# Will this change to a Trainium2 kernel pass its check?

The kernel runs 3 model parts in a row (switch, bloom560, glmedge) on the 8 cores of one Trainium2 chip. It is written with Tile and Bass and kept as a source tree under src/, which a build step joins into one file. The check builds it, runs it in the instruction-level simulator with the race detector on, and compares the outputs with a reference. The source before the change passes.

## The change

~~~diff
--- a/src/bloom560/attention.py
+++ b/src/bloom560/attention.py
@@ -47,8 +47,9 @@
         self.t["terms", self.x] = dve(v.tensor_tensor(a.cc2[:, h, own, 1], a.negm2[:, h, own], a.cc2[:, h, own, 0], op=ALU.subtract))
     def rows(self):
         k, a, nc = self.k, self.k.a, self.k.nc
+        s, out = self.slot()
+        warm(k, out[:, 0:512], 2)
         k.dve.wait(nc.tensor, self.t["terms", self.x])
-        s, out = self.slot()
         for i in self.tiles:
             last = nc.tensor.matmul(out[0:2, 128 * (i % 4) : 128 * (i % 4) + 128], a.cc2[:, self.h, i, :], a.ident[:], start=True, stop=True)
         k.pe.wait(nc.scalar, k.pe(last))
@@ -62,11 +63,12 @@
         t["s2"] += 1
         lo = max(128 * j, 512 * c)
         n = 512 * c + 512 - lo
+        if s >= 2:
+            k.act.wait(nc.tensor, t["exp", s - 2])
         if j == 0:
             self.wait_for(TURNED)
+            warm(k, 4 + s % 2, 2)
             k.act.wait(nc.tensor, t["rows", self.x])
-        if s >= 2:
-            k.act.wait(nc.tensor, t["exp", s - 2])
         out, diagonal = a.bank(4 + s % 2)[:, 0:n], 128 * j >= 512 * c
         last = nc.tensor.matmul(out, self.key[:, 128 * j : 128 * j + 128], self.q[:, lo : lo + n], start=True, stop=not diagonal)
         if diagonal:
@@ -134,13 +136,13 @@
     one.project(K)
     one.project(Q)
     one.project(V)
-    idle = lambda bank: (lambda: warm(k, bank, 1))
-    beside(phases[0], None, steps={0: idle(7), 1: idle(7), 2: idle(7), 3: one.turn}, ahead=phases[1])
+    idle = lambda: warm(k, 7, 1)
+    beside(phases[0], None, steps={0: idle, 1: idle, 2: idle, 3: one.turn}, ahead=phases[1])
     def keys():
         two.project(K, one.ticks[K])
         k.pe.wait(k.nc.sync, k.pe.n)
         loads()
-    beside(phases[1], phases[0], steps={i: idle(7) for i in range(4)}, tail=(keys, lambda: two.project(Q, one.ticks[V])))
+    beside(phases[1], phases[0], steps={i: idle for i in range(4)}, tail=(keys, lambda: two.project(Q, one.ticks[V])))
     free = lambda: [(k.act, t["sent", 0])]
     beside(phases[2], phases[1], steps={1: lambda: two.project(V, free()), 2: two.turn}, ahead=phases[3])
     beside(phases[3], phases[2])
--- a/src/common/warm.py
+++ b/src/common/warm.py
@@ -1,4 +1,5 @@
 def warm(k, bank, n):
+    out = k.a.bank(bank) if isinstance(bank, int) else bank
     for _ in range(n):
-        k.nc.tensor.matmul(k.a.bank(bank), k.a.zeros[:, 0:128], k.a.zeros[:], start=True, stop=True)
+        k.nc.tensor.matmul(out, k.a.zeros[:, 0:128], k.a.zeros[:], start=True, stop=True)
 
~~~

## Review

Nothing has been printed yet beyond the diff, which moves the slot() call and adds warm matmuls in rows() and in weigh() of src/bloom560/attention.py. This look opens that file from its start: what does slot() wait for, which bank does it return, and what stands around the two moved waits?

~~~text
$ cat -n src/bloom560/attention.py | sed -n '1,80p'
1	from src.bloom560.qkv import K, Q, TURNED, V, Projection
2	from src.common.arena import BF
3	from src.common.kernel import ACTF, ALU
4	from src.common.warm import warm
5	PHASES = ((0, 0), (1, 0), (0, 1), (1, 1))
6	SLOTS = 4
7	ALL = (slice(0, 128), slice(2, 130))
8	OWN = (slice(0, 64), slice(63, 127))
9	SUM = (64, 127)
10	class Phase:
11	    def __init__(self, k, x, t, projections):
12	        self.k, self.x, self.t, self.projections, self.scored = k, x, t, projections, []
13	        self.h, self.c = PHASES[x]
14	        self.q, self.key = (k.a.qb2, k.a.kb2) if self.h else (k.a.qa2, k.a.ka2)
15	        self.tiles, self.keys = range(4 * self.c, 4 * self.c + 4), range(4 * self.c + 4)
16	    def wait_for(self, *what):
17	        for projection in self.projections[: self.c + 1]:
18	            for m in what:
19	                for counter, tick in projection.ticks[m]:
20	                    counter.wait(self.k.nc.tensor, tick)
21	    def slot(self):
22	        s = self.t["s1"]
23	        self.t["s1"] += 1
24	        if ("read", s - 2) in self.t:
25	            counter, tick = self.t["read", s - 2]
26	            counter.wait(self.k.nc.tensor, tick)
27	        return s, self.k.a.bank(2 * (s % 2), 2)
28	    def score(self, i):
29	        k, a, nc = self.k, self.k.a, self.k.nc
30	        if not self.scored:
31	            self.wait_for(Q, K)
32	        self.scored.append(i)
33	        n, (s, out) = 128 * i + 128, self.slot()
34	        for x in range(0, n, 512):
35	            last = nc.tensor.matmul(out[:, x : min(n, x + 512)], self.q[:, 128 * i : 128 * i + 128], self.key[:, x : min(n, x + 512)], start=True, stop=True)
36	        k.pe.wait(nc.vector, k.pe(last))
37	        self.t["read", s] = k.dve, k.dve(nc.vector.tensor_tensor_reduce(
38	            out=out[:, 0:n], in0=out[:, 0:n], in1=a.alibi2[:, self.h, 1024 - n : 1024], scale=-1.0, scalar=3.0e38,
39	            op0=ALU.add, op1=ALU.min, accum_out=a.negm2[:, self.h, i : i + 1],
40	        ))
41	    def terms(self):
42	        a, v, h, dve = self.k.a, self.k.nc.vector, self.h, self.k.dve
43	        own = slice(self.tiles[0], self.tiles[-1] + 1)
44	        dve.wait(v, dve.n)
45	        dve.wait(v, dve(v.tensor_tensor(a.negm2[:, h, own], a.negm2[:, h, own], a.slr2[:, h, own], op=ALU.subtract)))
46	        dve.wait(v, dve(v.tensor_copy(a.cc2[:, h, own, 0], a.negm2[:, h, own])))
47	        self.t["terms", self.x] = dve(v.tensor_tensor(a.cc2[:, h, own, 1], a.negm2[:, h, own], a.cc2[:, h, own, 0], op=ALU.subtract))
48	    def rows(self):
49	        k, a, nc = self.k, self.k.a, self.k.nc
50	        k.dve.wait(nc.tensor, self.t["terms", self.x])
51	        s, out = self.slot()
52	        for i in self.tiles:
53	            last = nc.tensor.matmul(out[0:2, 128 * (i % 4) : 128 * (i % 4) + 128], a.cc2[:, self.h, i, :], a.ident[:], start=True, stop=True)
54	        k.pe.wait(nc.scalar, k.pe(last))
55	        at = 0 if self.h else 64
56	        tick = k.act(nc.scalar.copy(self.q[at : at + 2, 512 * self.c : 512 * self.c + 512], out[0:2, 0:512]))
57	        self.t["read", s] = k.act, tick
58	        self.t["rows", self.x] = tick
59	    def weigh(self, j):
60	        k, a, nc, t, c = self.k, self.k.a, self.k.nc, self.t, self.c
61	        s = t["s2"]
62	        t["s2"] += 1
63	        lo = max(128 * j, 512 * c)
64	        n = 512 * c + 512 - lo
65	        if j == 0:
66	            self.wait_for(TURNED)
67	            k.act.wait(nc.tensor, t["rows", self.x])
68	        if s >= 2:
69	            k.act.wait(nc.tensor, t["exp", s - 2])
70	        out, diagonal = a.bank(4 + s % 2)[:, 0:n], 128 * j >= 512 * c
71	        last = nc.tensor.matmul(out, self.key[:, 128 * j : 128 * j + 128], self.q[:, lo : lo + n], start=True, stop=not diagonal)
72	        if diagonal:
73	            last = nc.tensor.matmul(out[:, 0:128], a.ident[:], a.future[:], start=False, stop=True)
74	        k.pe.wait(nc.scalar, k.pe(last))
75	        if s >= SLOTS:
76	            k.pe.wait(nc.scalar, t["mix", s - SLOTS])
77	        t["exp", s] = k.act(nc.scalar.activation(a.pt2[:, s % SLOTS, 0:n], out, ACTF.Exp, bias=a.slr2[:, self.h, j : j + 1]))
78	        self.t[self.x, j] = s
79	    def mix(self, j):
80	        k, a, nc, t, c = self.k, self.k.a, self.k.nc, self.t, self.c
~~~

slot() waits for the reader stored under ("read", s - 2) and returns the two banks from 2 * (s % 2); weigh(), lines 59-78, uses bank 4 + s % 2. This look continues below line 78, where the diff's hunk in the driver lies: in which order do mix(), beside() and the phases issue rows(), weigh(), project() and turn()?

~~~text
$ cat -n src/bloom560/attention.py | sed -n '79,158p'
79	    def mix(self, j):
80	        k, a, nc, t, c = self.k, self.k.a, self.k.nc, self.t, self.c
81	        s, first = t[self.x, j], max(j, 4 * c)
82	        if j == 0 and self.x >= 2:
83	            k.act.wait(nc.tensor, t["sent", self.x - 2])
84	        k.act.wait(nc.tensor, t["exp", s])
85	        for i in range(first, 4 * c + 4):
86	            out = a.bank(6 + self.x % 2)[:, 128 * (i - 4 * c) : 128 * (i - 4 * c) + 128]
87	            p = a.pt2[:, s % SLOTS, 128 * (i - first) : 128 * (i - first) + 128]
88	            last = nc.tensor.matmul(out, p, a.v2[:, j, ALL[self.h]], start=j == 0 and i == first, stop=i == j, skip_group_check=True)
89	        t["mix", s] = t["mixed", self.x] = k.pe(last)
90	    def finish(self):
91	        k, a, nc, v, dve, bank = self.k, self.k.a, self.k.nc, self.k.nc.vector, self.k.dve, 6 + self.x % 2
92	        out = a.bank(bank).rearrange("p (u e) -> p u e", u=4)
93	        k.pe.wait(v, self.t["mixed", self.x])
94	        dve.wait(v, dve(v.reciprocal(a.rec2[:, 0:4], out[:, :, SUM[self.h]])))
95	        dve.wait(nc.tensor, dve(v.tensor_tensor(a.nat2[:], out[:, :, OWN[self.h]], a.rec2[:, 0:4].unsqueeze(2).broadcast_to([128, 4, 64]), op=ALU.mult)))
96	        turned = a.bank(bank, dtype=BF)[0:64, 0:512]
97	        for u in range(4):
98	            last = nc.tensor.transpose(turned[:, 128 * u : 128 * u + 128], a.nat2[:, u, :], a.ident[:])
99	        k.pe.wait(nc.scalar, k.pe(last))
100	        mix = a.mix2[64 * self.h : 64 * self.h + 64, :, 64 * self.c : 64 * self.c + 64].rearrange("p s (b j) -> p b s j", b=2)
101	        self.t["sent", self.x] = k.act(nc.scalar.copy(mix, turned.rearrange("p (b s j) -> p b s j", b=2, s=8)))
102	def beside(one, two, steps={}, tail=(), ahead=None):
103	    todo = [] if two is None else list(two.keys)
104	    behind = None
105	    for i in range(4):
106	        if one is not None and one.tiles[i] not in one.scored:
107	            one.score(one.tiles[i])
108	        for _ in range(-(-len(todo) // (4 - i))):
109	            j = todo.pop(0)
110	            two.weigh(j)
111	            if behind is not None:
112	                two.mix(behind)
113	            behind = j
114	        if i in steps:
115	            steps[i]()
116	    if one is not None:
117	        one.terms()
118	    if ahead is not None:
119	        ahead.score(ahead.tiles[0])
120	    if tail:
121	        tail[0]()
122	    if two is not None:
123	        two.mix(behind)
124	    if one is not None:
125	        one.rows()
126	    if tail:
127	        tail[1]()
128	    if two is not None:
129	        two.finish()
130	def attention(k, loads):
131	    t = {"s1": 0, "s2": 0}
132	    one, two = Projection(k, 0, (0, 1, 3, 5)), Projection(k, 1, (3, 1, 6, 6))
133	    phases = [Phase(k, x, t, (one, two)) for x in range(4)]
134	    one.project(K)
135	    one.project(Q)
136	    one.project(V)
137	    idle = lambda bank: (lambda: warm(k, bank, 1))
138	    beside(phases[0], None, steps={0: idle(7), 1: idle(7), 2: idle(7), 3: one.turn}, ahead=phases[1])
139	    def keys():
140	        two.project(K, one.ticks[K])
141	        k.pe.wait(k.nc.sync, k.pe.n)
142	        loads()
143	    beside(phases[1], phases[0], steps={i: idle(7) for i in range(4)}, tail=(keys, lambda: two.project(Q, one.ticks[V])))
144	    free = lambda: [(k.act, t["sent", 0])]
145	    beside(phases[2], phases[1], steps={1: lambda: two.project(V, free()), 2: two.turn}, ahead=phases[3])
146	    beside(phases[3], phases[2])
147	    beside(None, phases[3])
~~~

The diff lets warm() in src/common/warm.py take either an integer or a tile view, and src/bloom560/attention.py imports it at line 4. This look searches the whole of src/ for warm, bank and zeros: who calls warm, and where is zeros named?

~~~text
$ grep -rnE 'warm\(|bank\(|zeros|def bank' src
src/bloom560/sections.py:12:        pe="ps comb back_in ident z2 zeros",
src/bloom560/sections.py:16:        warm(k, 6, 6)
src/bloom560/sections.py:23:        pe="ps ident wqkv2 zall2_0 zall2_1 vt2 qa2 qb2 ka2 kb2 cc2 future pt2 v2 nat2 zeros",
src/bloom560/sections.py:33:        warm(k, 3, 16)
src/bloom560/sections.py:39:        pe="ps zeros ones brow2 ident y0b got2 wo2 z3 h3t hid2 y1b odd3h " + " ".join(f"wd2_{i}" for i in range(8)),
src/bloom560/sections.py:45:        warm(k, 2, 12)
src/bloom560/mlp.py:9:        bank = a.bank(3 + g % 4)
src/bloom560/front.py:17:        zt = a.bank(2 + i, dtype=BF)[:, 0:384]
src/bloom560/outproj.py:37:        zt = a.bank(bank, dtype=BF)
src/bloom560/attention.py:27:        return s, self.k.a.bank(2 * (s % 2), 2)
src/bloom560/attention.py:70:        out, diagonal = a.bank(4 + s % 2)[:, 0:n], 128 * j >= 512 * c
src/bloom560/attention.py:86:            out = a.bank(6 + self.x % 2)[:, 128 * (i - 4 * c) : 128 * (i - 4 * c) + 128]
src/bloom560/attention.py:92:        out = a.bank(bank).rearrange("p (u e) -> p u e", u=4)
src/bloom560/attention.py:96:        turned = a.bank(bank, dtype=BF)[0:64, 0:512]
src/bloom560/attention.py:137:    idle = lambda bank: (lambda: warm(k, bank, 1))
src/bloom560/prepare.py:50:    pe.wait(v, pe(columns.turn(k, a.bank(7))))
src/bloom560/prepare.py:51:    cols = dve(v.tensor_copy(a.cols[:], a.bank(7).bitcast(BF)[:, 0 : columns.NT]))
src/bloom560/prepare.py:54:        out = a.bank(7)[:, m : m + 1]
src/bloom560/prepare.py:62:    dve.wait(v, dve(v.tensor_tensor(a.bias2[:, 0:3], a.bank(7)[:, 0:3], a.cols[:, at : at + 3], op=ALU.add)))
src/bloom560/load.py:3:def load_qkv(k, zeros):
src/bloom560/load.py:5:    k.pool.wait(k.nc.sync, zeros)
src/bloom560/qkv.py:13:        cols, bank, head_a, head_b = slice(512 * c, 512 * c + 512), a.bank(self.banks[m]), slice(0, 64), slice(64, 128)
src/bloom560/qkv.py:26:        vt = a.bank(self.banks[TURNED], dtype=BF)[:, 0:512]
src/switch/experts.py:8:        outs = {t: a.bank(bank)[:, 256 * (t % 2) : 256 * (t % 2) + SLOTS] for t in tiles}
src/switch/experts.py:25:        out, cols = a.bank((5, 6, 4, 7)[m % 4]), slice(128 * m, 128 * m + 128)
src/switch/experts.py:37:def down(k, hid, zeros):
src/switch/experts.py:39:    k.pool.wait(nc.tensor, zeros)
src/switch/experts.py:42:        first, second = a.bank(low)[:, 0 : hi - lo], a.bank(high)[:, 0 : hi - lo]
src/switch/experts.py:61:            out = a.bank(banks[h])[:, (hi - lo) * h * (lo > 0) : (hi - lo) * (h * (lo > 0) + 1)]
src/switch/experts.py:69:            k.act(nc.scalar.copy(a.back[:, :, lo:hi], a.bank(3).rearrange("p (h f) -> p h f", h=2)))
src/switch/fallback.py:9:    turned = a.bank(2, dtype=BF)[:, 0:768]
src/switch/fallback.py:20:        cols, out = slice(128 * m, 128 * m + 128), a.bank(3)
src/switch/sections.py:12:        pe="ps ident zeros x1all h1t r1h r1l w_qkv qa1 qb1 k1 p1 pt1 v1 nat1 flip",
src/switch/sections.py:21:            zeros = k.pool(nc.gpsimd.memset(tile[:], 0.0))
src/switch/sections.py:40:        warm(k, 0, 4)
src/switch/sections.py:54:        k.pool.wait(nc.vector, zeros)
src/switch/sections.py:63:        attention.attention(k, {"ready": ready, "zeros": zeros, "bias": got_b})
src/switch/sections.py:71:        pe="ps ident selg compact xo got1 wo1 sel h1 rhl zeros below mown mexp ones mall blocks nrowb",
src/switch/sections.py:76:        warm(k, 6, 8)
src/switch/sections.py:85:        pe="ps sent_in compact hc w_e_gate w_e_up hid1 w_e_down expand eo zeros ident vrows wraw2 ba2 wext2 bx2",
(81 lines in all)
~~~

beside() issues score, weigh, mix and the step in its loop, then terms, the ahead score, tail[0], the last mix, rows, tail[1] and finish, and line 132 gives the projections banks (0, 1, 3, 5) and (3, 1, 6, 6). Projection, imported from src/bloom560/qkv.py at line 1, uses those banks. Which engine reads each projection bank, and which tick is recorded under K, Q, V and TURNED?

~~~text
$ cat -n src/bloom560/qkv.py | sed -n '1,50p'
1	from src.bloom560.config import KIN
2	from src.common.arena import BF
3	from src.common.kernel import ACTF, ALU, chain
4	Q, K, V, TURNED = range(4)
5	class Projection:
6	    def __init__(self, k, c, banks):
7	        self.k, self.c, self.banks, self.ticks = k, c, banks, {}
8	    def project(self, m, free=()):
9	        k, a, c, nc, v, s = self.k, self.k.a, self.c, self.k.nc, self.k.nc.vector, self.k.nc.scalar
10	        z = (a.zall2_1 if c else a.zall2_0)[:].rearrange("p r k (b j) -> p k b r j", b=2)
11	        for counter, tick in free:
12	            counter.wait(nc.tensor, tick)
13	        cols, bank, head_a, head_b = slice(512 * c, 512 * c + 512), a.bank(self.banks[m]), slice(0, 64), slice(64, 128)
14	        k.pe.wait(s, k.pe(chain(nc, bank.rearrange("p (b r j) -> p b r j", b=2, r=8), ((a.wqkv2[:, i, m, :], z[:, i, :, :, :]) for i in range(KIN)))))
15	        if m == V:
16	            self.ticks[V] = [(k.act, k.act(s.activation(a.vt2[:, cols], bank, ACTF.Identity, bias=a.bias2[:, 2:3])))]
17	            return
18	        k.pe.wait(v, k.pe.n)
19	        tile_a, tile_b, scale, bias_a = (a.ka2, a.kb2, 1.0, a.bias2[:, 1:2]) if m == K else (a.qa2, a.qb2, 0.125, a.bias2[:, 3:4])
20	        one = k.act(s.activation(tile_a[head_a, cols], bank[head_a, :], ACTF.Identity, bias=bias_a[head_a, :], scale=scale))
21	        two = k.dve(v.tensor_scalar(tile_b[head_b, cols], bank[head_b, :], a.bias2[head_b, m : m + 1], scale, op0=ALU.add, op1=ALU.mult))
22	        self.ticks[m] = [(k.act, one), (k.dve, two)]
23	    def turn(self):
24	        k, a, c, nc = self.k, self.k.a, self.c, self.k.nc
25	        k.act.wait(nc.tensor, self.ticks[V][0][1])
26	        vt = a.bank(self.banks[TURNED], dtype=BF)[:, 0:512]
27	        for i in range(4):
28	            last = nc.tensor.transpose(vt[:, 128 * i : 128 * i + 128], a.vt2[:, 512 * c + 128 * i : 512 * c + 128 * i + 128], a.ident[:])
29	        k.pe.wait(nc.scalar, k.pe(last))
30	        out = a.v2[:, 4 * c : 4 * c + 4, :].rearrange("p i (h e) -> p i h e", h=2)[:, :, :, 0:64]
31	        self.ticks[TURNED] = [(k.act, k.act(nc.scalar.copy(out, vt.rearrange("p (i h e) -> p i h e", i=4, h=2))))]
~~~

The grep named src/bloom560/sections.py lines 12-45 with a pe tile list holding zeros and ps for the attention section at line 23. This look opens that section: which engines are declared for the tiles?

~~~text
$ cat -n src/bloom560/sections.py | sed -n '1,60p'
1	from src.bloom560 import attention, front, load, mlp, outproj, prepare
2	from src.common.norm import LN_EXP
3	from src.common.order import finished, section
4	from src.common.warm import warm
5	from src.glmedge import front as glm_front
6	from src.glmedge import load as glm_load
7	from src.glmedge import mlp as glm_mlp
8	from src.switch import combine
9	def begin(k):
10	    with section(
11	        k, "bloom_norm",
12	        pe="ps comb back_in ident z2 zeros",
13	        act="ps y0b mv2 z2t",
14	        dve="y0b st2 mv2 z2 qa2 qb2 ka2 kb2 v2",
15	    ):
16	        warm(k, 6, 6)
17	        front.norm(k, *combine.combine(k))
18	        finished(k, k.dve, "z2t", "ps")
19	        prepare.pad(k)
20	def attend(k):
21	    with section(
22	        k, "bloom_attention",
23	        pe="ps ident wqkv2 zall2_0 zall2_1 vt2 qa2 qb2 ka2 kb2 cc2 future pt2 v2 nat2 zeros",
24	        act="ps bias2 qa2 ka2 qb2 vt2 v2 slr2 pt2 mix2",
25	        dve="ps bias2 qb2 kb2 alibi2 negm2 slr2 cc2 rec2 nat2",
26	        pool="strip3 odd3",
27	    ):
28	        glm_front.constants(k)
29	        def loads():
30	            load.load_up(k, (2, 7))
31	            load.load_row_biases(k)
32	            load.load_down(k, range(5))
33	        warm(k, 3, 16)
34	        attention.attention(k, loads)
35	def feed(k):
36	    nc = k.nc
37	    with section(
38	        k, "bloom_mlp",
39	        pe="ps zeros ones brow2 ident y0b got2 wo2 z3 h3t hid2 y1b odd3h " + " ".join(f"wd2_{i}" for i in range(8)),
40	        act="ps mv2 shift2 z3 h3t gm2f bm2f hid2 cols r3",
41	        dve="st2 mv2 shift2 z3 h3t gm2f bm2f junk3 r3 odd3 odd3r odd3h strip3 own3 g3 g3f w3u",
42	    ):
43	        late = load.load_down(k, (5, 6, 7))
44	        gain = glm_load.load_gain(k)
45	        warm(k, 2, 12)
46	        ticks = outproj.project(k)
47	        k.pe.wait(nc.sync, ticks[1])
48	        loaded = glm_load.load_gate_up(k) | {"g": gain}
49	        ready = outproj.norm(k, ticks)
50	        glm_front.own_rows(k)
51	        gelu = mlp.up(k, ready)
52	        finished(k, k.pe, *(f"wu2_{i}" for i in range(8)))
53	        k.pe.wait(nc.sync, k.pe.n)
54	        glm_load.load_down(k)
55	        nc.scalar.preload_act_table_set(LN_EXP)
56	        glm_mlp.fold(k, loaded, "gate", range(8))
57	        glm_mlp.fold(k, loaded, "up", range(4))
58	        done = mlp.down(k, gelu, late)
59	        glm_front.turn(k, *glm_front.round_rows(k, done))
60	        finished(k, k.dve, "x4own", "ps", "w3g")
~~~

The first grep stopped at 40 lines of 81 and printed no definition of bank, although warm() and slot() both call it. This look searches src/common for def lines: where are bank(), the counters' wait() and the call that increments them defined, and in which file does a name zeros get its memory?

~~~text
$ grep -rnE 'def |zeros' src/common
src/common/norm.py:3:def rstd(nc, out, var, eps):
src/common/norm.py:6:def mean_square(nc, engine, junk, x, n, out):
src/common/norm.py:12:def ln_stats(nc, stats, mv, chunks, eps):
src/common/warm.py:1:def warm(k, bank, n):
src/common/warm.py:3:        k.nc.tensor.matmul(k.a.bank(bank), k.a.zeros[:, 0:128], k.a.zeros[:], start=True, stop=True)
src/common/arena.py:9:def nbytes(free, dtype):
src/common/arena.py:15:    def __init__(self, tc, *plans):
src/common/arena.py:26:    def bank(self, b, n=1, dtype=F32):
src/common/arena.py:29:def stack(base, *items, end=BYTES):
src/common/stream.py:3:    def __init__(self, tc):
src/common/stream.py:7:    def reset(self):
src/common/stream.py:9:    def load(self, tensor, out, in_):
src/common/stream.py:19:def landed(engine, *tickets):
src/common/order.py:3:    def __init__(self, tc, name, engine):
src/common/order.py:6:    def __call__(self, ins, by=1):
src/common/order.py:10:    def wait(self, engine, tick):
src/common/order.py:14:    def reset(self):
src/common/order.py:16:def finished(k, counter, *names):
src/common/order.py:19:def section(k, name, **uses):
src/common/constants.py:15:    ("zeros", [512], BF),
src/common/constants.py:17:ALL = "ident flip future below blocks ones zeros count pos16 row16 counti"
src/common/constants.py:18:def build(k):
src/common/constants.py:20:    def ramp(tile, fill, compare, pattern, base=0, step=1):
src/common/constants.py:24:    for tile in (a.flip, a.future, a.below, a.blocks, a.zeros):
src/common/constants.py:39:def build_rows(k, late):
src/common/columns.py:7:def direct(k, tile, name, n, first=0, rows=128):
src/common/columns.py:10:def load_turned(k):
src/common/columns.py:13:def turn(k, out):
src/common/columns.py:15:def turned(a, name, i=0):
src/common/exchange.py:5:def exchange(k, parts, **pattern):
src/common/exchange.py:11:def on_rank0(k, work):
src/common/exchange.py:15:def to_rank0(k, tile, every, place):
src/common/exchange.py:28:def rows_to_rank0(k, tile, every, out):
src/common/exchange.py:34:    def store():
src/common/exchange.py:40:def columns_to_rank0(k, tile, every, out):
src/common/exchange.py:42:    def store():
src/common/kernel.py:8:    def __init__(self, tc, ins, outs, arena):
src/common/kernel.py:16:    def find_index(self):
src/common/kernel.py:19:def src(ap, offset, *dims):
src/common/kernel.py:21:def chain(nc, out, pairs):
~~~

src/bloom560/qkv.py shows act and DVE reads of banks 0, 1, 3, 5 and 6, with ticks stored at lines 16, 22 and 31; sections.py line 23 names zeros and ps for the tensor engine, but does not show where zeros is written. src/common/order.py holds the wait of the moved lines: is it a threshold, and what order do section() and finished() enforce at the edges for ps and zeros?

~~~text
$ cat -n src/common/order.py | sed -n '1,50p'
1	from contextlib import contextmanager
2	class Counter:
3	    def __init__(self, tc, name, engine):
4	        self.sem, self.engine, self.n = tc.alloc_semaphore(name), engine, 0
5	        self.seen = {}
6	    def __call__(self, ins, by=1):
7	        ins.then_inc(self.sem, by)
8	        self.n += by
9	        return self.n
10	    def wait(self, engine, tick):
11	        if tick > self.seen.get(engine, 0):
12	            engine.wait_ge(self.sem, tick)
13	            self.seen[engine] = tick
14	    def reset(self):
15	        self.n, self.seen = 0, {}
16	def finished(k, counter, *names):
17	    k.early.setdefault((counter.sem, counter.n), []).extend(getattr(k.a, x)[:] for x in names)
18	@contextmanager
19	def section(k, name, **uses):
20	    counters = dict(pe=k.pe, act=k.act, dve=k.dve, pool=k.pool)
21	    for c in counters.values():
22	        c.reset()
23	    k.stream.reset()
24	    k.early, done = {}, {}
25	    with k.tc.tile_critical(name=name, done=done):
26	        yield
27	        for which, names in uses.items():
28	            c = counters[which]
29	            assert c.n, (name, which)
30	            done.setdefault((c.sem, c.n), []).extend(getattr(k.a, x)[:] for x in names.split())
31	        for key, tensors in (*k.early.items(), *k.stream.done.items()):
32	            done.setdefault(key, []).extend(tensors)
~~~

The def grep put bank() at src/common/arena.py line 26 and zeros, as 512 BF elements, in src/common/constants.py line 15. Most of the new warms read zeros after loads() of line 142, where no earlier warm of this section stood. How does arena.py map a bank number to PSUM bytes, and how are SBUF tiles such as zeros placed by stack()?

~~~text
$ cat -n src/common/arena.py | sed -n '1,50p'
1	from concourse import mybir
2	BF, F32, I32 = mybir.dt.bfloat16, mybir.dt.float32, mybir.dt.int32
3	SIZE = {BF: 2, F32: 4, I32: 4}
4	BYTES = 210_944
5	W0 = 0
6	WD2, WU2, WO2, WQ2 = 0, 65_536, 131_072, 147_456
7	A0 = 158_208
8	C0 = 206_848
9	def nbytes(free, dtype):
10	    n = SIZE[dtype]
11	    for x in free:
12	        n *= x
13	    return n
14	class Arena:
15	    def __init__(self, tc, *plans):
16	        nc = tc.nc
17	        nc.alloc_sbuf_tensor("arena", [128, BYTES], mybir.dt.uint8)
18	        base = nc.sbuf_base - BYTES
19	        self.plan = {}
20	        for plan in plans:
21	            for name, (offset, free, dtype) in plan.items():
22	                assert name not in self.plan and offset % 32 == 0 and offset + nbytes(free, dtype) <= BYTES, name
23	                self.plan[name] = (offset, free, dtype)
24	                setattr(self, name, nc.alloc_sbuf_tensor_at(name, [128, *free], dtype, offset=base + offset))
25	        self.ps = nc.alloc_psum_tensor("ps", [128, 4096], F32)
26	    def bank(self, b, n=1, dtype=F32):
27	        view = self.ps[:, 512 * b : 512 * (b + n)]
28	        return view if dtype == F32 else view.bitcast(dtype)
29	def stack(base, *items, end=BYTES):
30	    plan, at = {}, base
31	    for name, free, dtype in items:
32	        plan[name] = (at, free, dtype)
33	        at += -(-nbytes(free, dtype) // 32) * 32
34	    assert at <= end, (items[-1][0], at, end)
35	    return plan
~~~

The listing of src/bloom560/sections.py printed glm_front.constants(k) at line 28, ahead of the first warm of that section, and arena placement is not yet shown for zeros. This look searches src for stack( calls, the constants plan and def constants: which file fixes the base address of zeros and its neighbours?

~~~text
$ grep -rnE 'stack\(|constants|CONST|wqkv2"|wu2_|wd2_' src
src/main.py:2:from src.common import constants
src/main.py:27:    arena = Arena(tc, constants.PLAN, switch_plan.PLAN, switch_plan.ROUTE, switch_plan.FALLBACK, bloom_plan.PLAN, glm_plan.PLAN)
src/bloom560/sections.py:28:        glm_front.constants(k)
src/bloom560/sections.py:39:        pe="ps zeros ones brow2 ident y0b got2 wo2 z3 h3t hid2 y1b odd3h " + " ".join(f"wd2_{i}" for i in range(8)),
src/bloom560/sections.py:52:        finished(k, k.pe, *(f"wu2_{i}" for i in range(8)))
src/bloom560/mlp.py:16:                w = getattr(a, f"wu2_{t}")
src/bloom560/mlp.py:32:            w = getattr(a, f"wd2_{m // 4}")
src/bloom560/plan.py:3:    **{f"wd2_{c}": (WD2 + 8192 * c, [4, 1024], BF) for c in range(8)},
src/bloom560/plan.py:4:    **{f"wu2_{c}": (WU2 + 8192 * c, [4096], BF) for c in range(8)},
src/bloom560/plan.py:5:    **stack(WO2, ("wo2", [8, 1024], BF)),
src/bloom560/plan.py:6:    **stack(WQ2, ("wraw2", [3, 6, 128], BF), ("wqkv2", [6, 3, 128], BF), end=A0),
src/bloom560/plan.py:7:    **stack(WU2 + 16_384, ("wext2", [3, 6, 128], BF), end=WU2 + 21_504),
src/bloom560/plan.py:8:    **stack(W0 + 57_344, ("alibi2", [2, 1024], F32), end=WU2),
src/bloom560/plan.py:9:    **stack(
src/bloom560/plan.py:14:    **stack(A0 + 22_016, ("zall2_0", [8, 6, 64], BF), ("zall2_1", [8, 6, 64], BF), ("mix2", [8, 128], BF), ("got2", [8, 128], BF)),
src/bloom560/plan.py:15:    **stack(A0 + 22_016, ("hid2", [32, 128], BF), ("h3t", [8, 128], BF), ("z3", [1024], BF)),
src/bloom560/plan.py:16:    **stack(A0 + 38_944, ("y1b", [1024], BF), ("brow2", [2, 1024], BF), end=A0 + 45_088),
src/bloom560/plan.py:17:    **stack(
src/bloom560/load.py:28:        tile = getattr(k.a, f"wu2_{c}")
src/bloom560/load.py:32:    tiles = {c: getattr(k.a, f"wd2_{c}") for c in chunks}
src/switch/sections.py:3:from src.common import columns, constants
src/switch/sections.py:15:        pool=constants.ALL + " gx2 bx2 wext2 r1 r1h r1l v1 mix1 qa1 qb1",
src/switch/sections.py:18:        early, late = constants.build(k)
src/switch/sections.py:66:        constants.build_rows(k, late)
src/switch/sections.py:86:        act="ps gm1f hc relu1 eo wraw2 ga2f wqkv2",
src/switch/plan.py:6:    **stack(E0, ("w_e_gate", [6, 1536], BF), ("w_e_up", [6, 1536], BF), ("w_e_down", [12, 768], BF), end=WU2),
src/switch/plan.py:7:    **stack(N0, ("w_raw", [3, 6, 192], BF), ("w_qkv", [6, 3, 128], BF), ("wo1", [8, 768], BF), end=WU2 + 65_536),
src/switch/plan.py:8:    **stack(WU2 + 28_672, ("xo", [768], BF)),
src/switch/plan.py:9:    **stack(WU2 + 30_720, ("bias_a", [1920], BF), ("bias_b", [1408], BF), end=N0),
src/switch/plan.py:10:    **stack(A0, ("x1all", [8, 768], BF), ("h1t", [6, 1024], BF)),
src/switch/plan.py:11:    **stack(WU2 + 24_576, ("rb1", [1024], F32)),
src/switch/plan.py:12:    **stack(A0, ("s1", [2, 1024], F32), ("p1", [2, 1024], BF), ("pt1", [2, 1024], BF), ("nat1", [4, 64], BF)),
src/switch/plan.py:13:    **stack(A0 + 24_576, ("qa1", [1024], BF), ("k1", [1024], BF), ("v1", [8, 2, 65], BF), ("qb1", [512], BF), ("mix1", [8, 128], BF), ("got1", [8, 128], BF)),
src/switch/plan.py:14:    **stack(
src/switch/plan.py:19:    **stack(WU2 + 21_504, ("junk_v", [768], BF), ("junk_s", [768], BF)),
src/switch/plan.py:20:    **stack(
src/switch/plan.py:25:    **stack(
src/switch/plan.py:30:FALLBACK = stack(
src/switch/plan.py:35:ROUTE = stack(
src/common/arena.py:29:def stack(base, *items, end=BYTES):
(50 lines in all)
~~~

Order.py lines 10-13 make each wait a threshold with a per-engine record, and lines 24-32 attach ps and zeros to the last pe tick; arena.py line 27 gives 512 columns per bank. The base of zeros is still not shown; constants.PLAN stands in src/common/constants.py. Where does it lie relative to C0, and which engine fills it?

~~~text
$ cat -n src/common/constants.py | sed -n '1,40p'
1	from src.common.arena import BF, C0, F32, stack
2	from src.common.columns import NT
3	from src.common.kernel import ALU
4	PLAN = stack(
5	    C0,
6	    ("vrows", [128], BF),
7	    ("cols", [NT], F32),
8	    ("ga1", [6], BF), ("gm1", [6], BF), ("ga1f", [6], F32), ("gm1f", [6], F32),
9	    ("ident", [128], BF),
10	    ("flip", [128], BF),
11	    ("future", [128], BF),
12	    ("below", [128], BF),
13	    ("blocks", [128], BF),
14	    ("ones", [128], BF),
15	    ("zeros", [512], BF),
16	)
17	ALL = "ident flip future below blocks ones zeros count pos16 row16 counti"
18	def build(k):
19	    a, g, pool = k.a, k.nc.gpsimd, k.pool
20	    def ramp(tile, fill, compare, pattern, base=0, step=1):
21	        g.affine_select(out=tile[:], in_=tile[:], pattern=pattern, compare_op=compare, fill=fill, base=base, channel_multiplier=step)
22	    pool.wait(g, pool(g.memset(a.ident[:], 0.0)))
23	    ramp(a.ident, 1.0, ALU.not_equal, [[-1, 128]])
24	    for tile in (a.flip, a.future, a.below, a.blocks, a.zeros):
25	        g.memset(tile[:], 0.0)
26	    early = pool(g.memset(a.ones[:], 1.0))
27	    pool.wait(g, early)
28	    ramp(a.flip, 1.0, ALU.not_equal, [[1, 128]], base=-127)
29	    ramp(a.future, -1.0e30, ALU.is_ge, [[1, 128]], step=-1)
30	    ramp(a.below, 1.0, ALU.is_ge, [[-1, 128]])
31	    ramp(a.blocks, 0.0625, ALU.is_ge, [[-16, 8], [0, 16]])
32	    g.iota(a.counti[:, 0:192], pattern=[[1, 192]], base=0, channel_multiplier=0)
33	    pool.wait(g, pool(g.iota(a.counti[:, 192:256], pattern=[[1, 64]], base=128, channel_multiplier=0)))
34	    pool.wait(g, pool(g.tensor_copy(a.count[:], a.counti[:])))
35	    pool.wait(g, pool(g.iota(a.counti[:, 0:32], pattern=[[16, 2], [1, 16]], base=0, channel_multiplier=0)))
36	    pool.wait(g, pool(g.tensor_copy(a.pos16[:].rearrange("p a j -> p (a j)"), a.counti[:, 0:32])))
37	    late = pool(g.iota(a.counti[:, 0:1], pattern=[[0, 1]], base=0, channel_multiplier=1))
38	    return early, late
39	def build_rows(k, late):
40	    a, v, dve = k.a, k.nc.vector, k.dve
~~~

src/main.py line 27 joins the plans, and plan.py lines 3-17 of src/bloom560 place wd2, wu2 and others, but the tiles of lines 9-13 and 17 onwards and their bounds were not printed. Most of the new zeros reads come after loads(). Does any tile of this plan, such as those that load_row_biases may fill, have an end that can reach the constants?

~~~text
$ cat -n src/bloom560/plan.py | sed -n '1,40p'
1	from src.common.arena import A0, BF, F32, W0, WD2, WO2, WQ2, WU2, stack
2	PLAN = {
3	    **{f"wd2_{c}": (WD2 + 8192 * c, [4, 1024], BF) for c in range(8)},
4	    **{f"wu2_{c}": (WU2 + 8192 * c, [4096], BF) for c in range(8)},
5	    **stack(WO2, ("wo2", [8, 1024], BF)),
6	    **stack(WQ2, ("wraw2", [3, 6, 128], BF), ("wqkv2", [6, 3, 128], BF), end=A0),
7	    **stack(WU2 + 16_384, ("wext2", [3, 6, 128], BF), end=WU2 + 21_504),
8	    **stack(W0 + 57_344, ("alibi2", [2, 1024], F32), end=WU2),
9	    **stack(
10	        A0,
11	        ("y0b", [768], BF), ("z2", [768], BF), ("z2t", [2, 6, 64], BF), ("qa2", [1024], BF), ("ka2", [1024], BF), ("qb2", [1024], BF), ("kb2", [1024], BF),
12	        ("vt2", [1024], BF), ("v2", [8, 130], BF), ("pt2", [4, 512], BF), ("nat2", [4, 64], BF), end=A0 + 22_016,
13	    ),
14	    **stack(A0 + 22_016, ("zall2_0", [8, 6, 64], BF), ("zall2_1", [8, 6, 64], BF), ("mix2", [8, 128], BF), ("got2", [8, 128], BF)),
15	    **stack(A0 + 22_016, ("hid2", [32, 128], BF), ("h3t", [8, 128], BF), ("z3", [1024], BF)),
16	    **stack(A0 + 38_944, ("y1b", [1024], BF), ("brow2", [2, 1024], BF), end=A0 + 45_088),
17	    **stack(
18	        A0 + 47_136,
19	        ("slope2", [2], BF), ("ga2", [6], BF), ("ba2", [6], BF), ("gx2", [6], BF), ("bx2", [6], BF), ("ga2f", [6], F32), ("gx2f", [6], F32),
20	        ("gm2", [8], BF), ("bm2", [8], BF), ("gm2f", [8], F32), ("bm2f", [8], F32), ("slr2", [2, 8], F32), ("negm2", [2, 8], F32),
21	        ("cc2", [2, 8, 2], BF), ("rec2", [8], F32), ("bias2", [4], F32), ("st2", [4, 6], F32), ("mv2", [2], F32), ("shift2", [1], F32), end=A0 + 48_160,
22	    ),
23	}
~~~

sections.py lines 28-32 run glm_front.constants(k) before the warms and load_up, load_row_biases and load_down inside loads(), and their bodies were not printed. This look searches src/bloom560/load.py and src/glmedge/front.py through one pattern over src: which destination does load_row_biases write, and does constants(k) touch PSUM?

~~~text
$ grep -rnE 'def load_row_biases|def constants|brow2|strip3|odd3\b' src
src/bloom560/sections.py:26:        pool="strip3 odd3",
src/bloom560/sections.py:39:        pe="ps zeros ones brow2 ident y0b got2 wo2 z3 h3t hid2 y1b odd3h " + " ".join(f"wd2_{i}" for i in range(8)),
src/bloom560/sections.py:41:        dve="st2 mv2 shift2 z3 h3t gm2f bm2f junk3 r3 odd3 odd3r odd3h strip3 own3 g3 g3f w3u",
src/bloom560/plan.py:16:    **stack(A0 + 38_944, ("y1b", [1024], BF), ("brow2", [2, 1024], BF), end=A0 + 45_088),
src/bloom560/outproj.py:6:    return k.nc.tensor.matmul(k.a.ps[:, lo : lo + 512], k.a.ones[0:1, :], k.a.brow2[0:1, i, lo : lo + 512], start=start, stop=False, skip_group_check=True)
src/bloom560/load.py:34:def load_row_biases(k):
src/bloom560/load.py:36:        k.stream.load(k.a.brow2, k.a.brow2[0:1, i, :], k.ins[f"bloom560_{name}"][:].unsqueeze(0))
src/glmedge/front.py:7:def constants(k):
src/glmedge/front.py:9:    pool.wait(g, pool(g.memset(a.strip3[:], 0.0)))
src/glmedge/front.py:10:    g.affine_select(out=a.strip3[:], in_=a.strip3[:], pattern=[[-2, 240]], compare_op=ALU.not_equal, fill=1.0, base=223, channel_multiplier=1)
src/glmedge/front.py:11:    pool.wait(g, pool(g.memset(a.odd3[:], 0.0)))
src/glmedge/front.py:12:    return pool(g.affine_select(out=a.odd3[:], in_=a.odd3[:], pattern=[[-2, 16]], compare_op=ALU.not_equal, fill=1.0, base=-1, channel_multiplier=1))
src/glmedge/front.py:14:    return k.dve(k.nc.vector.tensor_copy(k.a.own3[:], k.a.strip3[:, bass.ds(112 - k.pid * 16, 128)]))
src/glmedge/front.py:35:    dve.wait(v, dve(v.tensor_scalar_mul(a.odd3r[:], a.odd3[:], a.r3[:, 0:1])))
src/glmedge/plan.py:11:        ("own3", [128], BF), ("odd3", [16], BF), ("odd3r", [16], F32), ("odd3h", [2, 16], BF), ("r3", [2], F32), ("g3", [2, 8], BF), ("g3f", [2, 8], F32),
src/glmedge/plan.py:14:    **stack(A0 + 48_160, ("strip3", [240], BF)),
~~~

brow2, wd2 and wu2 end below C0, and the strip3 stack starts at A0 + 48160 and holds 240 BF, so 158208 + 48160 + 480 = 206848 = C0, where the constants start; the printed lines of constants(k) are gpsimd writes to strip3 and odd3. Does the changed kernel keep all reads ordered in the simulator?

## Verdict

1. The change adds tensor-engine zero matmuls into the slot bank in rows() and into bank 4 + s % 2 in weigh(), and swaps waits. idle(7) becomes an equivalent callable.
2. rows(): slot() (attention.py:24-26) still waits for the reader of slot s - 2, now before the terms wait. The row slots are s1 = 5, 9, 15, 19, all odd, so the warm writes the 512 columns of bank 2. Those slots wait for reads 3, 7, 13, 17. The projection of Q for the second half uses bank 3 (line 132), outside that view. The terms wait still precedes the reads of cc2.
3. weigh(): the exp s - 2 wait now precedes the warm. At j == 0, s2 is 0, 4, 8, 16, hence bank 4; lines 132 and 138-143 give projections, turn and idle other banks. The rows wait still precedes the read of q.
4. Counts: warm increments nothing. Counter.wait (order.py:10-13) is a threshold with a per-engine record, so swapped act waits stay valid. Each awaited tick was issued earlier in program order, so no cycle arises.
5. zeros is now read after loads(). wd2, wu2 and brow2 end below C0; zeros lies above it (constants.py:4-16).
6. Real matmuls follow with start=True, so zeros do not accumulate. Section edges keep ps and zeros under the last pe tick, which follows every warm.
7. The weightiest risk, a warm overwriting unread scores in bank 2 or 4, is closed by points 2 and 3.

Forecast: passes.

## The check

~~~text
tile_stack_switch_bloom560_glmedge.py: 39 modules, 1581 lines
Relative error of output 0 in the simulator: 4.050e-03
Relative error of output 1 in the simulator: 6.750e-03
Relative error of output 2 in the simulator: 8.001e-03
1 passed
~~~

## What the pass rests on

The changed kernel passed, with relative errors of 4.050e-03, 6.750e-03 and 8.001e-03, and the pass does not show why. The wait in slot() ahead of the new warm in rows() is the candidate, since lines 114-125 put little between score slot 3 and rows slot 5. Which file in lib/concourse describes when RaceCondition is raised?

~~~text
$ grep -rnE 'RaceCondition|race_detect|detect_race|SemaphoreRace' lib/concourse
(library or docs, not printed)
~~~

The search pointed to lib/concourse/race_detector.pyi, where line 41 declares RaceCondition and line 44 a PSUM bank subclass of it. Lines 1-80 of that file are next, reached from those line numbers: what distinguishes the bank conflict from a plain race, and does detection depend on declared order or on simulated time?

~~~text
$ cat -n lib/concourse/race_detector.pyi | sed -n '1,80p'
(library or docs, not printed)
~~~

race_detector.pyi, in lines 44-49, describes a bank conflict as either two engines reaching the same PSUM bank inside the same quadrant of 32 partitions without an order, be they reads and whether or not the bytes overlap, or two matmuls of different row tiles that write the bank; no time rule is shown in those lines. The patch places the warm of rows() ahead of slot() with the bank unchanged. Does the detector report the tensor engine against DVE on bank 2?

slot() makes the tensor engine wait for the reader of slot s - 2 before the warm of rows() writes bank 2. With the warm ahead of slot(), phase 0 has waited for read 2 through score slot 4, but not for read 3, the DVE tensor_tensor_reduce on bank 2 (attention.py:37-40). The terms wait and the slot wait then come after the warm. The zero matmuls should be unordered against that DVE access, and the race detector should raise a RaceCondition or its bank-conflict subclass.

~~~diff
--- a/src/bloom560/attention.py
+++ b/src/bloom560/attention.py
@@ -47,8 +47,8 @@
         self.t["terms", self.x] = dve(v.tensor_tensor(a.cc2[:, h, own, 1], a.negm2[:, h, own], a.cc2[:, h, own, 0], op=ALU.subtract))
     def rows(self):
         k, a, nc = self.k, self.k.a, self.k.nc
+        warm(k, a.bank(2 * (self.t["s1"] % 2)), 2)
         s, out = self.slot()
-        warm(k, out[:, 0:512], 2)
         k.dve.wait(nc.tensor, self.t["terms", self.x])
         for i in self.tiles:
             last = nc.tensor.matmul(out[0:2, 128 * (i % 4) : 128 * (i % 4) + 128], a.cc2[:, self.h, i, :], a.ident[:], start=True, stop=True)
~~~

Data race: the build should succeed, and the run should end with RaceCondition or PsumBankConflict between a tensor-engine matmul of warm.py and the DVE tensor_tensor_reduce of attention.py on PSUM bank 2, likely in phase 0.

~~~text
tile_stack_switch_bloom560_glmedge.py: 39 modules, 1581 lines
E   concourse.bass_interp.WorkerRaceCondition: Worker process crashed during simulation: 1 (exit code 1), 2 (exit code 1), 3 (exit code 1), 4 (exit code 1), 5 (exit code 1), 6 (exit code 1), 7 (exit code 1), 8 (exit code 1)
E   Worker 1 raised bass_rust.PsumBankConflict: PSUM bank conflict (core 0): DVE READ(ps) and the earlier PE WRITE(ps) both use PSUM bank 2, partitions 0-31, and nothing orders them: the earlier instruction is PE instruction #735 and engine DVE is only synchronized with PE instructions through #728. Two engines may not access one 2048-byte PSUM bank within the same 32-partition quadrant at the same time, reads included and whether or not their bytes overlap (here partitions 0-127 on PE and 0-127 on DVE): the bank is one single-ported RAM per partition and the hardware does not arbitrate. On trn2 the NEFF runs to completion and NRT reports TRAINIUM_NC_ERROR_TYPE_PSUM_COLLISION (NRT_EXEC_COMPLETED_WITH_ERR, code 1004), a colliding read can return corrupted data and a colliding Activation or DVE write is mostly dropped; measured for every pairing of a PE write, an Activation read or write and a DVE read or write in one block, clean across quadrants and across banks. Order the two with a semaphore wait, or put them on different banks. (neuron-cc's scheduler fences such pairs, in a pass c
E   Prior Instruction I-2119 :  PE Matmult out=[dt.float32@ps_set+1024:[[4096, 128], [1, 512]]] in=[dt.bfloat16@timed_kernel/zeros_106_set:[[512, 128], [1, 512]], dt.bfloat16@timed_kernel/zeros_106_set:[[512, 128], [1, 128]]] start_tensor_calc=True stop_tensor_calc=True tile_size=(128, 128) tile_position=(0, 0)  layer=timed_kernel
E   Current Instruction I-2100 : DVE TENSOR_TENSOR_REDUCE_ADD_MIN wait:S[pe]>=99 out=[dt.float32@ps_set+1024:[[4096, 128], [1, 512]], dt.float32@timed_kernel/negm2_232_set+3:[[16, 128], [1, 1]]] in=[dt.float32@ps_set+1024:[[4096, 128], [1, 512]], dt.float32@timed_kernel/alibi2_199_set+512:[[2048, 128], [1, 512]], 300000000000000000000000000000000000000, -1] isa_opcode=174 verify=True op_name=TENSOR_TENSOR_REDUCE_ADD_MIN rd1_en=True subdim=0 shape=CustomDveShape.TTSS imm2=0.0 row=2 perf_max=0 stateful=False  layer=timed_kernel
E   Prior WRITE AP: PhysicalAccessPattern(ap=[[4096, 128], [1, 512]], offset=1024, dtype=dt.float32, dynamic_ap_info=None, memref='ps', memsetref='ps_set', shape_register=None, bass_ap=None)
E   Current READ AP: PhysicalAccessPattern(ap=[[4096, 128], [1, 512]], offset=1024, dtype=dt.float32, dynamic_ap_info=None, memref='ps', memsetref='ps_set', shape_register=None, bass_ap=None)
E   Prior Instruction Traceback:
E     File "test_sim_stack_switch_bloom560_glmedge.py", line 1161, in test_tile_stack_switch_bloom560_glmedge
E       _rtest()
E     File "test_sim_stack_switch_bloom560_glmedge.py", line 867, in test_tile_stack_switch_bloom560_glmedge
E       _ret = tile_stack_switch_bloom560_glmedge_kernel(tc, ins, outs)
E     File "src/main.py:29, in tile_stack_switch_bloom560_glmedge_kernel
E       schedule__run(k)
E     File "src/schedule.py:19, in schedule__run
E       bloom560_sections__attend(k)
E     File "src/bloom560/sections.py:34, in bloom560_sections__attend
E       bloom560_attention__attention(k, loads)
E     File "src/bloom560/attention.py:140, in bloom560_attention__attention
E       bloom560_attention__beside(phases[0], None, steps={0: idle, 1: idle, 2: idle, 3: one.turn}, ahead=phases[1])
E     File "src/bloom560/attention.py:127, in bloom560_attention__beside
E       one.rows()
E     File "src/bloom560/attention.py:50, in rows
E       common_warm__warm(k, a.bank(2 * (self.t["s1"] % 2)), 2)
E     File "src/common/warm.py:4, in common_warm__warm
E       k.nc.tensor.matmul(out, k.a.zeros[:, 0:128], k.a.zeros[:], start=True, stop=True)
E   Current Instruction Traceback:
E     File "test_sim_stack_switch_bloom560_glmedge.py", line 1161, in test_tile_stack_switch_bloom560_glmedge
E       _rtest()
E     File "test_sim_stack_switch_bloom560_glmedge.py", line 867, in test_tile_stack_switch_bloom560_glmedge
E       _ret = tile_stack_switch_bloom560_glmedge_kernel(tc, ins, outs)
E     File "src/main.py:29, in tile_stack_switch_bloom560_glmedge_kernel
E       schedule__run(k)
E     File "src/schedule.py:19, in schedule__run
E       bloom560_sections__attend(k)
E     File "src/bloom560/sections.py:34, in bloom560_sections__attend
E       bloom560_attention__attention(k, loads)
E     File "src/bloom560/attention.py:140, in bloom560_attention__attention
E       bloom560_attention__beside(phases[0], None, steps={0: idle, 1: idle, 2: idle, 3: one.turn}, ahead=phases[1])
E     File "src/bloom560/attention.py:109, in bloom560_attention__beside
E       one.score(one.tiles[i])
...
E       return self.custom_op(
E     File "concourse/bass.py", line 1227, in custom_op
E   (The other workers' errors are in this exception's `raised`, and on stderr.)
1 failed
~~~

## Why

In rows() of src/bloom560/attention.py, the changed version calls slot(), which makes the tensor engine wait for the reader of slot s - 2, ahead of the new zero matmuls. For phase 0 that reader is the DVE tensor_tensor_reduce of score slot 3 on bank 2 of the PSUM tensor ps. With the warm moved ahead of slot(), the run ended in PsumBankConflict on bank 2 between a warm matmul from rows() and that DVE instruction from score(), with nothing ordering them. The runs do not isolate the swapped waits in weigh() or the warm on bank 4.

In the source before the change and in the version that passed, the tensor engine's writes to the slot bank in rows() came after a wait covering the reader of slot s - 2; the version with a warm ahead of that wait failed.

Read before the verdict: src/bloom560/attention.py:1-80, src/bloom560/attention.py:79-158, src/bloom560/qkv.py:1-50, src/bloom560/sections.py:1-60, src/common/order.py:1-50, src/common/arena.py:1-50, src/common/constants.py:1-40, src/bloom560/plan.py:1-40.
